# Will this change to a Trainium2 kernel pass its check?

The kernel runs 3 model parts in a row (unet, mamba780, pythia1b) on the 8 cores of one Trainium2 chip. It is written with Tile and Bass and kept as a source tree under src/, which a build step joins into one file. The check builds it, runs it in the instruction-level simulator with the race detector on, and compares the outputs with a reference. The source before the change passes.

## The change

~~~diff
--- a/src/common/consts.py
+++ b/src/common/consts.py
@@ -30,6 +30,7 @@
     g.affine_select(out=by_group, in_=by_group, compare_op=OP.not_equal, fill=1.0, base=0, pattern=[[0, 4], [-1, 4], [0, 8]], channel_multiplier=1)
     g.memset(s.identf[:], 0.0)
     diagonal(nc, s.identf[:], 128, 1.0)
+    g.memset(s.ones[:], 1.0)
     g.memset(s.mhalf[:], -0.5)
     g.memset(s.epsc[:, 0:1], 0.0)
     g.memset(s.epsc[:, 1:2], 1e-6)
@@ -49,7 +50,6 @@
 def third(k):
     nc, s = k.nc, k.s
     g = nc.gpsimd
-    g.memset(s.ones[:], 1.0)
     g.memset(s.onesf[:], 1.0)
     g.memset(s.negmask[:], 0.0)
     g.affine_select(out=s.negmask[:], in_=s.negmask[:], compare_op=OP.is_ge, fill=NEG, base=0, pattern=[[1, 128]], channel_multiplier=-1)
--- a/src/common/exchange.py
+++ b/src/common/exchange.py
@@ -1,6 +1,6 @@
 from contextlib import contextmanager
 from src.common.types import GROUP
-LOCAL = 2
+LOCAL = 3
 @contextmanager
 def opened(k, outs, pieces):
     with k.tc.collective(replica_groups=GROUP, shared_outs=outs, sems=pieces + LOCAL) as cc:
--- a/src/common/stream.py
+++ b/src/common/stream.py
@@ -6,11 +6,17 @@
         for dst, src in parts:
             k.nc.sync.dma_start(out=dst, in_=src).then_inc(k.ring[slot], 16)
         done[(k.ring[slot], 16 * len(parts))] = [tensor[:]]
-def now(k, name, loads, queue=None):
-    done, q = {}, queue or k.nc.sync
+def now(k, name, loads):
+    done = {}
     with k.tc.tile_critical(name=name, done=done):
-        for slot, tensor, parts in loads:
+        issue(k, done, loads)
+def start(k, x, vectors, weights):
+    done = {}
+    with k.tc.tile_critical(name="first_loads", done=done):
+        issue(k, done, x)
+        for slot, tensor, parts in vectors:
             for dst, src in parts:
-                q.dma_start(out=dst, in_=src).then_inc(k.ring[slot], 16)
+                k.nc.scalar.dma_start(out=dst, in_=src).then_inc(k.ring[slot], 16)
             done[(k.ring[slot], 16 * len(parts))] = [tensor[:]]
+        issue(k, done, weights, [(k.ring[slot], 16 * len(parts))])
 
--- /dev/null
+++ b/src/common/warm.py
@@ -0,0 +1,5 @@
+def warm(k, n, bank):
+    for _ in range(n):
+        m = k.nc.tensor.matmul(k.bank(bank), lhsT=k.s.ident[:], rhs=k.s.ones[:, 0:1].broadcast_to([128, 512]), start=True, stop=True)
+    m.then_inc(k.pe, 1)
+
--- a/src/loads.py
+++ b/src/loads.py
@@ -10,9 +10,10 @@
 def by_chunk(w, src):
     return [(w[:], src.rearrange("(c p) n -> p c n", p=128))]
 def start(k):
+    return [(0, k.s.xt, [(k.s.xt[:], k.i["unet_x"][:, :].rearrange("(a p) c -> p a c", p=128))])]
+def first(k):
     s, i = k.s, k.i
-    return [(0, s.xt, [(s.xt[:], i["unet_x"][:, :].rearrange("(a p) c -> p a c", p=128))]),
-            (1, s.wc1, taps(s.wc1, i["unet_w_c1"])),
+    return [(1, s.wc1, taps(s.wc1, i["unet_w_c1"])),
             (2, s.kn, [(s.kn[:], i["pythia1b_k_past"][:, 0].rearrange("b s e -> s b e"))])]
 def conv0(k):
     s, i = k.s, k.i
@@ -26,21 +27,18 @@
             (6, s.wo0, [(s.wo0[:], by_head[0])]), (7, s.wo1, [(s.wo1[:], by_head[1])])]
 def qkv(k):
     s, i = k.s, k.i
-    return [(8, s.wdt, repeated(s.wdt, i["mamba780_w_dt"][:, :])), (9, s.wu, repeated(s.wu, k.own(i["mamba780_w_u"][:, :], 384)))]
+    return [(8, s.wdt, repeated(s.wdt, i["mamba780_w_dt"][:, :])), (9, s.wu, repeated(s.wu, k.own(i["mamba780_w_u"][:, :], 384))),
+            (10, s.wbc, repeated(s.wbc, i["mamba780_w_u"][:, 3072:3328]))]
 def scores(k):
     s, i = k.s, k.i
-    return [(10, s.wbc, repeated(s.wbc, i["mamba780_w_u"][:, 3072:3328])), (11, s.wz, repeated(s.wz, i["mamba780_w_z"][:, :]))]
-def proj(k):
-    s, i = k.s, k.i
-    return [(0, s.wmo, by_chunk(s.wmo, i["mamba780_w_o"][:, :]))]
+    return [(11, s.wz, repeated(s.wz, i["mamba780_w_z"][:, :])), (3, s.pk, by_chunk(s.pk, i["pythia1b_w_k"][:, :])),
+            (4, s.pv, by_chunk(s.pv, i["pythia1b_w_v"][:, :])), (0, s.wmo, by_chunk(s.wmo, i["mamba780_w_o"][:, :]))]
 def project(k):
     s, i = k.s, k.i
-    return [(1, s.pup, by_chunk(s.pup, i["pythia1b_w_up"][:, :])), (3, s.pk, by_chunk(s.pk, i["pythia1b_w_k"][:, :]))]
+    return [(1, s.pup, by_chunk(s.pup, i["pythia1b_w_up"][:, :])), (2, s.po, by_chunk(s.po, i["pythia1b_w_o"][:, :]))]
 def tail(k):
     s, i = k.s, k.i
-    return [(4, s.pv, by_chunk(s.pv, i["pythia1b_w_v"][:, :])), (5, s.val, [(s.val[:], i["pythia1b_v_past"][:, 0].rearrange("b s e -> s b e"))])]
+    return [(5, s.val, [(s.val[:], i["pythia1b_v_past"][:, 0].rearrange("b s e -> s b e"))])]
 def down(k, first, last):
     return [(6 + n, k.s.pdown, [(k.s.pdown[:, 2 * n : 2 * n + 2, :], k.i["pythia1b_w_down"][256 * n : 256 * n + 256, :].rearrange("(c p) n -> p c n", p=128))]) for n in range(first, last)]
-def norm(k):
-    return [*down(k, 1, 4), (0, k.s.po, by_chunk(k.s.po, k.i["pythia1b_w_o"][:, :]))]
 
--- a/src/mamba/intake.py
+++ b/src/mamba/intake.py
@@ -2,27 +2,37 @@
 from src.common.types import FN, OP
 from src.mamba.config import CHUNKS, CUT, D, EPS, ORDER, OUT, T, UH
 def chunk(s, c):
-    return getattr(s, f"xf{c % 5}")[:, c // 5, :] if c < 10 else s.xe[:, c - 10, :]
+    return getattr(s, f"xf{c % 5}")[:, c // 5, :]
+def prepare(k):
+    g, s = k.nc.gpsimd, k.s
+    g.memset(s.sel5[:], 0.0)
+    g.affine_select(out=s.sel5[:], in_=s.sel5[:], compare_op=OP.not_equal, fill=1.0, base=0, pattern=[[-1, 5], [1, 128]], channel_multiplier=-5)
+    g.memset(s.u[:, :, UH - 3 : UH], 0.0)
+    g.memset(s.ones96[:], 1.0)
 def local_moves(k):
     nc, s = k.nc, k.s
-    nc.gpsimd.memset(s.u[:, :, UH - 3 : UH], 0.0)
-    nc.gpsimd.memset(s.ones96[:], 1.0)
-    for c in ORDER[0:10]:
-        n = 26 if c < 6 else 25
-        nc.sync.dma_start(out=s.xe[c // 2 : 5 * (n - 1) + c // 2 + 1 : 5, c % 2, :], in_=chunk(s, c)[0:n])
     nc.sync.dma_start(out=k.y0d[:, 1280:1536], in_=k.y0d[:, 0:256])
     mine = bass.ds(k.pid * OUT, OUT)
     nc.sync.dma_start(out=s.xres24[:], in_=k.y0d[CUT:T, mine])
     nc.sync.dma_start(out=s.xres[:], in_=k.y0d[0:T, mine].rearrange("(a p) c -> p a c", p=128))
     nc.sync.dma_start(out=k.o[0][:, :], in_=k.y0d[:, 0:1280])
+def repeat(k):
+    for n in range(2):
+        for a in range(5):
+            m = k.nc.tensor.matmul(k.bank(n, 128, T), lhsT=k.s.sel5[:, a, :], rhs=chunk(k.s, 2 * a + n)[0:26], start=a == 0, stop=a == 4)
+        m.then_inc(k.pe, 1)
 def gains(k):
     for i, c in enumerate(ORDER):
-        k.nc.vector.tensor_scalar(k.s.xg[:, c, :], chunk(k.s, c), k.s.gamf[:, c : c + 1], None, OP.mult).then_inc(k.dve, 1)
+        if c >= 10:
+            k.nc.vector.wait_ge(k.pe, i)
+        k.nc.vector.tensor_scalar(k.s.xg[:, c, :], chunk(k.s, c) if c < 10 else k.bank(c - 10, 128, T), k.s.gamf[:, c : c + 1], None, OP.mult).then_inc(k.dve, 1)
 def squares(k):
     for i, c in enumerate(ORDER):
         if i >= 4:
             k.nc.scalar.wait_ge(k.pe, i - 3)
-        k.nc.scalar.activation(k.s.sq[:, i % 4, :], chunk(k.s, c), FN.Square).then_inc(k.act, 1)
+        if c >= 10:
+            k.nc.scalar.wait_ge(k.dve, i + 1)
+        k.nc.scalar.activation(k.s.sq[:, i % 4, :], chunk(k.s, c) if c < 10 else k.bank(c - 10, 128, T), FN.Square).then_inc(k.act, 1)
 def summed(k, i):
     k.nc.tensor.wait_ge(k.act, i + 1)
     for tt in range(3):
--- a/src/mamba/plan.py
+++ b/src/mamba/plan.py
@@ -9,7 +9,7 @@
     *[(f"xf{n}", "late", 2560 + 1536 * n, (128, 2, 384), BF) for n in range(5)],
     *[(f"mgall{n}", "late", 6144 * (n % 2), (128, 8, 384), BF) for n in range(3)],
     ("xg", "act", 0, (128, 12, 384), BF),
-    ("xe", "act", 9216, (128, 2, 384), BF),
+    ("sel5", "act", 9216, (26, 5, 128), BF),
     ("act5", "act", 10752, (128, 5, 384), BF),
     ("gate", "act", 14592, (128, 3, 384), BF),
     ("rbc", "act", 16896, (128, 384), F32),
--- a/src/mamba/project.py
+++ b/src/mamba/project.py
@@ -4,9 +4,9 @@
 from src.mamba.config import CHUNKS, CUT, ORDER, T, TAIL, UH
 BANK = (4, 5, 0, 1, 4)
 CONV = (2, 7, 6, 2, 7)
-READY = (11, 12, 16, 18, 21)
+READY = (13, 14, 18, 20, 23)
 SCALED = (15, 16, 17, 18, 26)
-DONE = (19, 20, 22, 23, 25)
+DONE = (21, 22, 24, 25, 27)
 CONV_FREE = (0, 0, 0, 15, 16)
 def taps(k):
     for t in range(5):
@@ -28,6 +28,8 @@
             m = t.matmul(k.bank(CONV[n], 128, T), lhsT=s.dtap[:, n, j, :], rhs=s.u[:, n, UH - 3 + j : UH - 3 + j + T], start=j == 0, stop=j == 3)
         m.then_inc(k.pe, 1)
     for i, c in enumerate(ORDER):
+        if i == 10:
+            intake.repeat(k)
         t.wait_ge(k.dve, i + 1)
         last = [tile(0, c, i), tile(1, c, i), t.matmul(k.bank(6, 96, T), lhsT=s.wdt96[:, c, :], rhs=s.xg[:, c, :], start=i == 0, stop=i == CHUNKS - 1)]
         if i == CHUNKS - 1:
@@ -36,6 +38,7 @@
         if i:
             intake.summed(k, i - 1)
     intake.summed(k, CHUNKS - 1)
+    t.wait_ge(k.act, 12)
     whole(2)
     intake.spread(k)
     whole(3)
@@ -55,14 +58,14 @@
         v.wait_ge(k.pe, READY[n])
         v.tensor_mul(s.u[:, n, UH : UH + T], k.bank(BANK[n], 128, T), s.rbc[:]).then_inc(k.dve, 1)
     intake.gains(k)
-    intake.root(k, pe=15, dve=12)
+    intake.root(k, pe=17, dve=12)
     v.wait_ge(k.act, 13)
     v.tensor_mul(s.rem[:], k.bank(6, 96, T), s.rbc[0:96]).then_inc(k.dve, 1)
     for n in range(4):
         scaled(n)
     steps.running_sum(k, act=14, dve=18)
     scaled(4)
-    v.wait_ge(k.pe, 24)
+    v.wait_ge(k.pe, 26)
     v.tensor_tensor(s.gate24[:], k.bank(5, 128, 3 * TAIL).rearrange("p (n t) -> p n t", n=3), s.rbc[:, CUT:T].unsqueeze(1).broadcast_to([128, 3, TAIL]), OP.mult).then_inc(k.dve, 1)
 def scalar_engine(k):
     s, a = k.s, k.nc.scalar
@@ -70,7 +73,7 @@
         a.wait_ge(k.pe, DONE[n])
         a.activation(s.act5[:, n, :], k.bank(CONV[n], 128, T), FN.Silu).then_inc(k.act, 1)
     intake.squares(k)
-    a.wait_ge(k.pe, 17)
+    a.wait_ge(k.pe, 19)
     a.copy(s.rbc[:], k.bank(3, 128, T)).then_inc(k.act, 1)
     steps.positive(k, dve=14)
     for n in range(4):
@@ -80,10 +83,10 @@
     silu(4)
 def project(k, loads):
     s = k.s
-    x = [getattr(s, f"xf{n}")[:] for n in range(5)] + [s.xe[:]]
-    done = {(k.pe, 25): [s.wu[:], s.wbc[:], s.wz[:], s.wdt96[:], s.dtap[:], s.ones[:], s.identf[:], s.u[:], s.sq[:], s.rt[:], s.xg[:], *k.whole(*range(8))],
-            (k.act, 20): [*x, s.act5[:], s.gate24[:], s.dtv[:], s.sq[:], s.rbc[:], s.dtc[:], *k.whole(2, 6, 7)],
-            (k.dve, 27): [*x, s.xg[:], s.gamf[:], s.u[:], s.rem[:], s.run[:], s.parts[:], s.hi[:], s.rt[:], s.rbc[:], s.gate24[:], s.ones96[:], s.dtc[:], *k.whole(0, 4, 5, 6, 7)],
+    x = [getattr(s, f"xf{n}")[:] for n in range(5)] + [s.sel5[:]]
+    done = {(k.pe, 27): [*x, s.wu[:], s.wbc[:], s.wz[:], s.wdt96[:], s.dtap[:], s.ones[:], s.identf[:], s.u[:], s.sq[:], s.rt[:], s.xg[:], *k.whole(*range(8))],
+            (k.act, 20): [*x[:5], s.act5[:], s.gate24[:], s.dtv[:], s.sq[:], s.rbc[:], s.dtc[:], *k.whole(0, 2, 6, 7)],
+            (k.dve, 27): [*x[:5], s.xg[:], s.gamf[:], s.u[:], s.rem[:], s.run[:], s.parts[:], s.hi[:], s.rt[:], s.rbc[:], s.gate24[:], s.ones96[:], s.dtc[:], *k.whole(0, 4, 5, 6, 7)],
             (k.pool, 1): [s.rt[:], s.mhalf[:]]}
     with k.tc.tile_critical(name="mamba_project", done=done):
         stream.issue(k, done, loads, [(k.dve, 10)])
--- a/src/schedule.py
+++ b/src/schedule.py
@@ -9,8 +9,7 @@
         mamba(k)
         pythia(k)
 def unet(k):
-    stream.now(k, "first_loads", loads.start(k))
-    stream.now(k, "unet_vectors", vectors.residues(k), k.nc.scalar)
+    stream.start(k, loads.start(k), vectors.residues(k), loads.first(k))
     consts.first(k)
     consts.second(k)
     k.read_index()
@@ -30,8 +29,9 @@
     u_at.attend(k, loads.scores(k))
     steps.prepare(k)
     vectors.turn_pythia(k)
+    m_in.prepare(k)
     cache.turn_keys(k, 8, 12, (4, 5))
-    proj.output(k, loads.proj(k))
+    proj.output(k)
 def mamba(k):
     m_in.local_moves(k)
     m_pr.project(k, loads.project(k))
@@ -43,7 +43,7 @@
     ssd.gate(k, 2)
     ssd.grams(k)
 def pythia(k):
-    p_in.norm(k, loads.norm(k))
+    p_in.norm(k, loads.down(k, 1, 4))
     for a in range(2):
         ssd.pair(k, a)
         m_out.send(k, a)
--- a/src/unet/conv.py
+++ b/src/unet/conv.py
@@ -2,6 +2,7 @@
 from src.common.groupnorm import constants, scale_and_bias
 from src.common.types import FN, OP
 from src.common.vectors import UNET
+from src.common.warm import warm
 from src.unet.config import BIAS, SCALE, T, TAPS
 from src.unet.intake import pieces, silu
 ORDER = (1, 0, 2)
@@ -40,8 +41,8 @@
     h, out = pieces(k, src), pieces(k, dst)
     with exchange.opened(k, [p[:] for p in out], 5) as cc:
         used = [*constants(s), *k.whole(0, 2, 7)]
-        done = {(k.pe, 9): [w[:], *(p[:] for p in h), s.qsel[:], s.vrow_u[:], s.rsel[:], s.pb[:], *([s.ident[:], s.x0a[:], s.x0q[:], s.x0b[:]] if which else [])],
-                (k.pool, 1): used}
+        done = {(k.pe, 9): [w[:], *(p[:] for p in h), s.qsel[:], s.vrow_u[:], s.rsel[:], s.pb[:], *([s.x0a[:], s.x0q[:], s.x0b[:]] if which else [])],
+                (k.pe, 10): [s.ident[:], s.ones[:], *k.whole(6)], (k.pool, 1): used}
         if which:
             done |= {(k.dve, 12): [s.hla[:], *used], (k.act, 4): [s.hlb[:], s.x1a[:], s.x1b[:], s.pb[:], *used]}
         else:
@@ -52,6 +53,7 @@
             a.wait_ge(k.pe, 5)
             a.copy(s.pb[:], k.bank(2)).then_inc(k.act, 1)
             scale_and_bias(k, (1, k.bank(1, 128, 128), 6), (0, k.bank(0), 8), vg, vb, pe=8, dve=0, pool=0)
+            warm(k, 14, 6)
             if which:
                 a.wait_ge(k.pe, 7)
                 a.copy(s.x1b[:], k.bank(3, 32)).then_inc(k.act, 1)
--- a/src/unet/intake.py
+++ b/src/unet/intake.py
@@ -2,6 +2,7 @@
 from src.common.groupnorm import constants, scale_and_bias
 from src.common.types import FN
 from src.common.vectors import UNET, turn_residues
+from src.common.warm import warm
 from src.unet.config import BIAS, SCALE, T
 def pieces(k, which):
     return [getattr(k.s, f"h{which}{n}") for n in range(5)]
@@ -17,7 +18,7 @@
     out = pieces(k, "a")
     with exchange.opened(k, [p[:] for p in out], 5) as cc:
         used = [*constants(s), *k.whole(0, 2, 7)]
-        done = {(k.pe, 5): [s.xt[:], s.ident[:], s.vrow_u[:]], (k.act, 3): [s.x0a[:], s.x0b[:], s.x0q[:]], (k.act, 4): [s.hla[:]], (k.act, 5): [s.hlb[:], *used], (k.dve, 12): [*used, *k.whole(6)], (k.pool, 1): used}
+        done = {(k.pe, 5): [s.xt[:], s.vrow_u[:]], (k.pe, 6): [s.ident[:], s.ones[:], *k.whole(5)], (k.act, 3): [s.x0a[:], s.x0b[:], s.x0q[:]], (k.act, 4): [s.hla[:]], (k.act, 5): [s.hlb[:], *used], (k.dve, 12): [*used, *k.whole(6)], (k.pool, 1): used}
         with k.tc.tile_critical(name="unet_intake", done=done):
             for g in range(4):
                 m = t.matmul(k.bank(1, 128, 128)[32 * g : 32 * g + 32], lhsT=s.xt[:, g, 4:160:5], rhs=s.ident[:], start=True, stop=True)
@@ -34,6 +35,7 @@
                 nc.scalar.wait_ge(sem, count)
                 nc.scalar.copy(dst[:], src).then_inc(k.act, 1)
             scale_and_bias(k, (1, k.bank(1, 128, 128), 1), (0, k.bank(0), 2), UNET.index("g_r1"), UNET.index("b_r1"), pe=4, dve=0, pool=0, vectors=4)
+            warm(k, 18, 5)
             silu(k, (11, 12))
         exchange.gather(k, cc, exchange.channels(out, s.hla, s.hlb, T))
 
--- a/src/unet/plan.py
+++ b/src/unet/plan.py
@@ -31,9 +31,9 @@
     ("negm", "act", 39040, (128, 12), BF),
     ("rec", "act", 39072, (128, 12), F32),
     ("vaug", "act", 39168, (128, 4, 3, 66), BF),
-    ("y0a", "act", 33408, (128, 512), BF),
-    ("y0b", "act", 34432, (32, 512), BF),
-    ("y0tok", "act", 35456, (128, 4, 160), BF),
+    ("y0b", "w_unet", 12288, (32, 512), BF),
+    ("y0tok", "w_unet", 13312, (128, 4, 160), BF),
+    ("y0a", "w_unet", 14592, (128, 512), BF),
     ("pt0", "late", 2560, (128, 4, 512), BF),
     ("pt1", "late", 6656, (128, 4, 512), BF),
     ("mixtok0", "w_unet", 0, (128, 4, 64), BF),
--- a/src/unet/proj.py
+++ b/src/unet/proj.py
@@ -1,8 +1,8 @@
-from src.common import exchange, stream
+from src.common import exchange
 from src.common.types import OP
 from src.common.vectors import UNET
 from src.unet.config import T
-def output(k, loads):
+def output(k):
     nc, s = k.nc, k.s
     t, v, a = nc.tensor, nc.vector, nc.scalar
     steps = [(s.wos[:, i, :], s.mixs_all[:].rearrange("p r f -> p (r f)")[:, i * T : i * T + T]) for i in range(4)]
@@ -13,7 +13,6 @@
         done = {(k.pe, 2): [s.wos[:], s.wo0[:], s.wo1[:], s.mixs_all[:], s.mix0_all[:], s.mix1_all[:]], (k.pe, 5): [s.qsel[:], s.pb[:], s.ident[:]],
                 (k.dve, 1): [s.y0a[:]], (k.dve, 2): [s.y0b[:], s.x1a[:], s.x1b[:], s.uvec[:], *k.whole(0, 2)], (k.act, 3): [s.y0tok[:], s.pb[:], *k.whole(2, 4, 5)]}
         with k.tc.tile_critical(name="unet_proj", done=done):
-            stream.issue(k, done, loads, [(k.pe, 1)])
             for lo, hi in ((0, 4), (4, 12), (12, 20)):
                 for n in range(lo, hi):
                     m = t.matmul(k.bank(2)[32 * (n % 4) : 32 * (n % 4) + 32], lhsT=steps[n][0][:, 4:160:5], rhs=steps[n][1], start=n < 4, stop=n >= 16)
~~~

## Review

The diff moves y0b, y0tok and y0a in src/unet/plan.py from region act to region w_unet at 12288 to 15616. This look asks which tiles are placed in w_unet, with which offsets, in which files, and where the region itself gets its size.

~~~text
$ grep -rnE 'w_unet|"late", [0-9]|y0a|y0b|y0tok' src
src/mamba/plan.py:9:    *[(f"xf{n}", "late", 2560 + 1536 * n, (128, 2, 384), BF) for n in range(5)],
src/mamba/plan.py:10:    *[(f"mgall{n}", "late", 6144 * (n % 2), (128, 8, 384), BF) for n in range(3)],
src/mamba/plan.py:32:    ("xres24", "late", 10240, (24, 192), BF),
src/mamba/plan.py:33:    ("ones96", "late", 10624, (96, 384), F32),
src/pythia/plan.py:3:    ("pdown", "w_unet", 0, (128, 8, 2048), BF),
src/pythia/plan.py:17:    ("hwm", "w_unet", 32768, (128, 16, 24), F32),
src/common/arena.py:5:    "w_unet": (0, 34560),
src/common/consts.py:16:    ("ga", "late", 10752, (128, 128), F32),
src/common/consts.py:17:    ("gb", "late", 11264, (128, 128), F32),
src/common/consts.py:18:    ("gind", "late", 11776, (4, 128), F32),
src/unet/proj.py:14:                (k.dve, 1): [s.y0a[:]], (k.dve, 2): [s.y0b[:], s.x1a[:], s.x1b[:], s.uvec[:], *k.whole(0, 2)], (k.act, 3): [s.y0tok[:], s.pb[:], *k.whole(2, 4, 5)]}
src/unet/proj.py:30:            for tile, (y, x1, ps) in enumerate(((s.y0a, s.x1a, k.bank(0)), (s.y0b, s.x1b, k.bank(1, 32)))):
src/unet/proj.py:35:                m = t.matmul(k.bank(4, 128, 128, g * 128), lhsT=s.y0a[:, g * 128 : g * 128 + 128], rhs=s.ident[:], start=True, stop=True)
src/unet/proj.py:39:                m = t.matmul(k.bank(5, 128, 32, 32 * g), lhsT=s.y0b[:, g * 128 : g * 128 + 128], rhs=s.ident[0:32, 0:32], start=True, stop=True)
src/unet/proj.py:41:            tok = s.y0tok[:].rearrange("p g (m r) -> p g r m", r=5)
src/unet/proj.py:48:        exchange.gather(k, cc, [*exchange.channels(xf, s.y0a, s.y0b, 384), (rows, s.y0tok[:], "R p a c -> S p a (R c)", None)])
src/unet/plan.py:3:    ("wc1", "w_unet", 0, (128, 3, 10, 160), BF),
src/unet/plan.py:4:    ("wc2", "w_unet", 9600, (128, 3, 10, 160), BF),
src/unet/plan.py:5:    ("wqkv", "w_unet", 19200, (128, 10, 576), BF),
src/unet/plan.py:6:    ("wo0", "w_unet", 30720, (64, 8, 160), BF),
src/unet/plan.py:7:    ("wo1", "late", 0, (64, 8, 160), BF),
src/unet/plan.py:8:    ("wos", "w_unet", 33280, (64, 4, 160), BF),
src/unet/plan.py:11:    ("mix0_all", "w_unet", 4096, (64, 8, 512), BF),
src/unet/plan.py:34:    ("y0a", "act", 33408, (128, 512), BF),
src/unet/plan.py:35:    ("y0b", "act", 34432, (32, 512), BF),
src/unet/plan.py:36:    ("y0tok", "act", 35456, (128, 4, 160), BF),
src/unet/plan.py:37:    ("pt0", "late", 2560, (128, 4, 512), BF),
src/unet/plan.py:38:    ("pt1", "late", 6656, (128, 4, 512), BF),
src/unet/plan.py:39:    ("mixtok0", "w_unet", 0, (128, 4, 64), BF),
src/unet/plan.py:40:    ("mixtok1", "w_unet", 512, (128, 4, 64), BF),
src/unet/plan.py:41:    ("mixtoks", "w_unet", 1024, (128, 2, 64), BF),
src/unet/plan.py:42:    ("mix0", "w_unet", 1280, (64, 512), BF),
src/unet/plan.py:43:    ("mix1", "w_unet", 2304, (64, 512), BF),
src/unet/plan.py:44:    ("mixs", "w_unet", 3328, (64, 256), BF),
~~~

The last result listed w_unet as 34560 bytes at src/common/arena.py:5, mix0_all at 4096 with 8192 bytes, so it ends at 12288, just where the new y0b begins. src/unet/proj.py:13 also names mix1_all and mixs_all, which the pattern did not place. This look asks where src/unet/plan.py places those two and whether they cover 12288 to 15616.

~~~text
$ cat -n src/unet/plan.py | sed -n '1,50p'
1	from src.common.types import BF, F32
2	TENSORS = [
3	    ("wc1", "w_unet", 0, (128, 3, 10, 160), BF),
4	    ("wc2", "w_unet", 9600, (128, 3, 10, 160), BF),
5	    ("wqkv", "w_unet", 19200, (128, 10, 576), BF),
6	    ("wo0", "w_unet", 30720, (64, 8, 160), BF),
7	    ("wo1", "late", 0, (64, 8, 160), BF),
8	    ("wos", "w_unet", 33280, (64, 4, 160), BF),
9	    *[(f"ha{n}", "act", 2048 * n, (128, 2, 512), BF) for n in range(5)],
10	    *[(f"hb{n}", "act", 10240 + 2048 * n, (128, 2, 512), BF) for n in range(5)],
11	    ("mix0_all", "w_unet", 4096, (64, 8, 512), BF),
12	    ("mix1_all", "act", 10240, (64, 8, 512), BF),
13	    ("mixs_all", "act", 18432, (64, 8, 256), BF),
14	    ("x1a", "act", 22528, (128, 512), F32),
15	    ("x1b", "act", 24576, (32, 512), F32),
16	    ("x0a", "act", 26624, (128, 512), BF),
17	    ("x0b", "act", 27648, (32, 512), BF),
18	    ("x0q", "act", 28672, (128, 128), BF),
19	    ("hla", "act", 28928, (128, 512), BF),
20	    ("hlb", "act", 29952, (32, 512), BF),
21	    ("pb", "act", 30976, (128, 512), BF),
22	    ("qtmp", "act", 30976, (64, 256), F32),
23	    ("nrm", "act", 32000, (128, 32), F32),
24	    ("xt", "act", 32128, (128, 4, 160), BF),
25	    ("q0", "act", 33408, (65, 512), BF),
26	    ("q1", "act", 34432, (65, 512), BF),
27	    ("qs", "act", 35456, (65, 256), BF),
28	    ("k0", "act", 35968, (65, 512), BF),
29	    ("k1", "act", 36992, (65, 512), BF),
30	    ("ks", "act", 38016, (65, 512), BF),
31	    ("negm", "act", 39040, (128, 12), BF),
32	    ("rec", "act", 39072, (128, 12), F32),
33	    ("vaug", "act", 39168, (128, 4, 3, 66), BF),
34	    ("y0a", "act", 33408, (128, 512), BF),
35	    ("y0b", "act", 34432, (32, 512), BF),
36	    ("y0tok", "act", 35456, (128, 4, 160), BF),
37	    ("pt0", "late", 2560, (128, 4, 512), BF),
38	    ("pt1", "late", 6656, (128, 4, 512), BF),
39	    ("mixtok0", "w_unet", 0, (128, 4, 64), BF),
40	    ("mixtok1", "w_unet", 512, (128, 4, 64), BF),
41	    ("mixtoks", "w_unet", 1024, (128, 2, 64), BF),
42	    ("mix0", "w_unet", 1280, (64, 512), BF),
43	    ("mix1", "w_unet", 2304, (64, 512), BF),
44	    ("mixs", "w_unet", 3328, (64, 256), BF),
45	]
~~~

Neither mix1_all nor mixs_all lies in w_unet (src/unet/plan.py:12-13 put both in act), so they do not cover the range. The new y0 tiles overlap wc2 at 9600 to 19200, and pdown from 0. Hazards: y0 against wc2 and pdown, sel5 in act, ones earlier, shifted counts, LOCAL, banks. This look asks how src/common/arena.py turns shared bytes into ordering or refusal.

~~~text
$ cat -n src/common/arena.py | sed -n '1,60p'
1	from types import SimpleNamespace
2	from src.common.types import BF, F32, P
3	TOTAL = 212480
4	ZONES = {
5	    "w_unet": (0, 34560),
6	    "w_mamba": (34560, 36256),
7	    "w_pythia": (70816, 77824),
8	    "late": (148640, 12288),
9	    "const": (160928, 10752),
10	    "act": (171680, 40800),
11	}
12	SIZE = {BF: 2, F32: 4}
13	def width(shape, dtype):
14	    n = SIZE[dtype]
15	    for d in shape[1:]:
16	        n *= d
17	    return n
18	def place(nc, plans):
19	    nc.alloc_sbuf_tensor("slab_head", [P, 8], F32)
20	    base = nc.sbuf_base + (-nc.sbuf_base) % 128
21	    nc.alloc_sbuf_tensor("slab", [P, (TOTAL + 128) // 4], F32)
22	    s = SimpleNamespace()
23	    for name, zone, offset, shape, dtype in (row for plan in plans for row in plan):
24	        start, size = ZONES[zone]
25	        assert offset % 32 == 0 and offset + width(shape, dtype) <= size, (name, offset, width(shape, dtype), size)
26	        setattr(s, name, nc.alloc_sbuf_tensor_at(name, list(shape), dtype, offset=base + start + offset))
27	    return s
28	def banks(nc):
29	    out = []
30	    for b in (0, 2):
31	        pair = nc.alloc_psum_tensor(f"bank{b}", [P, 1024], F32)
32	        out += [(pair, 0), (pair, 512)]
33	    return out + [(nc.alloc_psum_tensor(f"bank{b}", [P, 512], F32), 0) for b in range(4, 8)]
~~~

src/common/arena.py:18-27 places tensors at fixed addresses and asserts only alignment and zone size, so it does not refuse overlaps. Offsets 12288, 13312 and 14592 are multiples of 32 and fit. The first grep showed src/unet/proj.py as writer and reader of y0. This look asks which counts release y0a, y0b, y0tok and mix0_all.

~~~text
$ cat -n src/unet/proj.py | sed -n '1,50p'
1	from src.common import exchange, stream
2	from src.common.types import OP
3	from src.common.vectors import UNET
4	from src.unet.config import T
5	def output(k, loads):
6	    nc, s = k.nc, k.s
7	    t, v, a = nc.tensor, nc.vector, nc.scalar
8	    steps = [(s.wos[:, i, :], s.mixs_all[:].rearrange("p r f -> p (r f)")[:, i * T : i * T + T]) for i in range(4)]
9	    steps += [(w[:, r, :], mix[:, r, :]) for w, mix in ((s.wo0, s.mix0_all), (s.wo1, s.mix1_all)) for r in range(8)]
10	    xf = [getattr(s, f"xf{n}") for n in range(5)]
11	    rows = k.y0d[:, 0:1280].rearrange("(a p) c -> p a c", p=128)
12	    with exchange.opened(k, [*(p[:] for p in xf), rows], 6) as cc:
13	        done = {(k.pe, 2): [s.wos[:], s.wo0[:], s.wo1[:], s.mixs_all[:], s.mix0_all[:], s.mix1_all[:]], (k.pe, 5): [s.qsel[:], s.pb[:], s.ident[:]],
14	                (k.dve, 1): [s.y0a[:]], (k.dve, 2): [s.y0b[:], s.x1a[:], s.x1b[:], s.uvec[:], *k.whole(0, 2)], (k.act, 3): [s.y0tok[:], s.pb[:], *k.whole(2, 4, 5)]}
15	        with k.tc.tile_critical(name="unet_proj", done=done):
16	            stream.issue(k, done, loads, [(k.pe, 1)])
17	            for lo, hi in ((0, 4), (4, 12), (12, 20)):
18	                for n in range(lo, hi):
19	                    m = t.matmul(k.bank(2)[32 * (n % 4) : 32 * (n % 4) + 32], lhsT=steps[n][0][:, 4:160:5], rhs=steps[n][1], start=n < 4, stop=n >= 16)
20	                if hi == 20:
21	                    m.then_inc(k.pe, 1)
22	                for n in range(lo, hi):
23	                    for q in range(4):
24	                        m = t.matmul(k.bank(0)[32 * q : 32 * q + 32], lhsT=steps[n][0][:, q:160:5], rhs=steps[n][1], start=n == 0, stop=n == 19)
25	            m.then_inc(k.pe, 1)
26	            a.wait_ge(k.pe, 1)
27	            a.copy(s.pb[:], k.bank(2)).then_inc(k.act, 1)
28	            t.wait_ge(k.act, 1)
29	            t.matmul(k.bank(1, 32), lhsT=s.qsel[:], rhs=s.pb[:], start=True, stop=True).then_inc(k.pe, 1)
30	            for tile, (y, x1, ps) in enumerate(((s.y0a, s.x1a, k.bank(0)), (s.y0b, s.x1b, k.bank(1, 32)))):
31	                v.wait_ge(k.pe, 2 + tile)
32	                v.scalar_tensor_tensor(y[:], ps, s.uvec[0 : ps.shape[0], UNET.index("b_o"), tile : tile + 1], x1[:], OP.add, OP.add).then_inc(k.dve, 1)
33	            t.wait_ge(k.dve, 1)
34	            for g in range(4):
35	                m = t.matmul(k.bank(4, 128, 128, g * 128), lhsT=s.y0a[:, g * 128 : g * 128 + 128], rhs=s.ident[:], start=True, stop=True)
36	            m.then_inc(k.pe, 1)
37	            t.wait_ge(k.dve, 2)
38	            for g in range(4):
39	                m = t.matmul(k.bank(5, 128, 32, 32 * g), lhsT=s.y0b[:, g * 128 : g * 128 + 128], rhs=s.ident[0:32, 0:32], start=True, stop=True)
40	            m.then_inc(k.pe, 1)
41	            tok = s.y0tok[:].rearrange("p g (m r) -> p g r m", r=5)
42	            a.wait_ge(k.pe, 4)
43	            for g in range(4):
44	                m = a.copy(tok[:, g, 0:4, :], k.bank(4, 128, 128, g * 128).rearrange("p (r m) -> p r m", r=4))
45	            m.then_inc(k.act, 1)
46	            a.wait_ge(k.pe, 5)
47	            a.copy(tok[:, :, 4, :], k.bank(5, 128, 128).rearrange("p (g m) -> p g m", g=4)).then_inc(k.act, 1)
48	        exchange.gather(k, cc, [*exchange.channels(xf, s.y0a, s.y0b, 384), (rows, s.y0tok[:], "R p a c -> S p a (R c)", None)])
~~~

src/unet/proj.py:19 and 24 read mix1_all through the steps built at line 9, and line 13 lists it under pe 2; lines 32 and 43-47 write the y0 tiles. The diff's sel5 is at act 9216 with 5 * 128 * 2 = 1280 bytes, ending at 10496, past mix1_all's start at 10240: a strong hazard if prepare runs before unet_proj. This look asks which calls stand between the attention and proj.output in src/schedule.py.

~~~text
$ cat -n src/schedule.py | sed -n '1,70p'
1	from src import loads
2	from src.common import consts, stream, vectors
3	from src.mamba import intake as m_in, output as m_out, project as m_pr, ssd, steps, tail as m_tail
4	from src.pythia import cache, heads, intake as p_in, output as p_out
5	from src.unet import attention as u_at, conv, intake as u_in, proj, qkv as u_qkv
6	def run(k):
7	    with k.tc.manual_schedule():
8	        unet(k)
9	        mamba(k)
10	        pythia(k)
11	def unet(k):
12	    stream.now(k, "first_loads", loads.start(k))
13	    stream.now(k, "unet_vectors", vectors.residues(k), k.nc.scalar)
14	    consts.first(k)
15	    consts.second(k)
16	    k.read_index()
17	    stream.now(k, "unet_biases", vectors.heads(k))
18	    u_in.intake(k)
19	    conv.first(k, loads.conv0(k))
20	    stream.now(k, "mamba_vectors", vectors.mamba(k))
21	    consts.third(k)
22	    vectors.turn_heads(k)
23	    cache.turn_keys(k, 0, 4, (4, 5))
24	    conv.second(k, loads.conv1(k))
25	    stream.now(k, "pythia_vectors", vectors.pythia(k))
26	    vectors.turn_mamba(k)
27	    m_pr.taps(k)
28	    cache.turn_keys(k, 4, 8, (4, 5))
29	    u_qkv.project(k, loads.qkv(k))
30	    u_at.attend(k, loads.scores(k))
31	    steps.prepare(k)
32	    vectors.turn_pythia(k)
33	    cache.turn_keys(k, 8, 12, (4, 5))
34	    proj.output(k, loads.proj(k))
35	def mamba(k):
36	    m_in.local_moves(k)
37	    m_pr.project(k, loads.project(k))
38	    m_tail.tail(k, loads.tail(k))
39	    ssd.gate(k, 0)
40	    m_out.tail(k, loads.down(k, 0, 1))
41	    p_in.receive(k)
42	    ssd.gate(k, 1)
43	    ssd.gate(k, 2)
44	    ssd.grams(k)
45	def pythia(k):
46	    p_in.norm(k, loads.norm(k))
47	    for a in range(2):
48	        ssd.pair(k, a)
49	        m_out.send(k, a)
50	    m_out.part(k, 0)
51	    ssd.pair(k, 2)
52	    m_out.send(k, 2)
53	    heads.heads(k)
54	    p_in.residual(k)
55	    p_out.down(k)
56	    m_out.part(k, 1)
57	    m_out.part(k, 2)
58	    p_out.finish(k)
59	    m_out.finish(k)
~~~

The diff's prepare also fills u and ones96 early. This look asks where src/mamba/plan.py places u, sel5's predecessor xe and ones96, so that each early fill can be set against tiles still in use.

~~~text
$ cat -n src/mamba/plan.py | sed -n '1,50p'
1	from src.common.types import BF, F32
2	TENSORS = [
3	    ("wz", "w_mamba", 0, (128, 12, 384), BF),
4	    ("wmo", "w_mamba", 9216, (128, 24, 192), BF),
5	    ("wu", "w_mamba", 18432, (128, 12, 384), BF),
6	    ("wbc", "w_mamba", 27648, (128, 12, 256), BF),
7	    ("wdt", "w_mamba", 33792, (128, 12, 6), BF),
8	    ("wdt96", "w_mamba", 33952, (128, 12, 96), BF),
9	    *[(f"xf{n}", "late", 2560 + 1536 * n, (128, 2, 384), BF) for n in range(5)],
10	    *[(f"mgall{n}", "late", 6144 * (n % 2), (128, 8, 384), BF) for n in range(3)],
11	    ("xg", "act", 0, (128, 12, 384), BF),
12	    ("xe", "act", 9216, (128, 2, 384), BF),
13	    ("act5", "act", 10752, (128, 5, 384), BF),
14	    ("gate", "act", 14592, (128, 3, 384), BF),
15	    ("rbc", "act", 16896, (128, 384), F32),
16	    ("parts", "act", 18432, (96, 384), BF),
17	    ("vdt", "act", 19200, (128, 3, 384), BF),
18	    ("gt", "act", 21504, (128, 768), BF),
19	    ("mloc", "act", 23040, (128, 3, 384), BF),
20	    ("xres", "act", 25344, (128, 3, 192), BF),
21	    ("y1", "act", 26496, (128, 3, 192), BF),
22	    ("u", "act", 27648, (128, 5, 400), BF),
23	    ("sq", "act", 31648, (128, 4, 384), BF),
24	    ("dtv", "act", 34720, (96, 384), F32),
25	    ("run", "act", 36256, (96, 384), F32),
26	    ("rem", "act", 37792, (96, 384), F32),
27	    ("hi", "act", 39328, (96, 384), BF),
28	    ("rt", "act", 40096, (128, 8), F32),
29	    ("dtt", "act", 40128, (128, 3, 6), F32),
30	    ("pexp", "act", 40224, (96, 6, 24), BF),
31	    ("gate24", "act", 40512, (128, 3, 24), F32),
32	    ("xres24", "late", 10240, (24, 192), BF),
33	    ("ones96", "late", 10624, (96, 384), F32),
34	    ("g24", "act", 27648, (128, 3, 24), BF),
35	    ("ex24", "act", 27808, (128, 3, 6, 24), BF),
36	    ("m24", "act", 28672, (128, 3, 6, 24), BF),
37	    ("w24", "act", 29536, (128, 3, 24), F32),
38	    ("q24", "act", 29824, (128, 3, 24), BF),
39	    ("mg24", "act", 29984, (128, 3, 24), BF),
40	    ("ss24", "act", 30144, (1, 24), F32),
41	    ("mg24all", "act", 30240, (128, 8, 72), BF),
42	    ("ss24all", "act", 31392, (8, 24), F32),
43	    ("y1t", "act", 31488, (24, 192), BF),
44	    ("r24", "act", 31872, (24, 2), F32),
45	    ("dx", "act", 27648, (128, 2, 768), BF),
46	    ("mm", "act", 30720, (128, 2, 768), BF),
47	    ("wtmp", "act", 33792, (128, 384), F32),
48	    ("msq", "act", 35328, (128, 384), BF),
49	    ("ssrow", "act", 36096, (128, 3), F32),
50	    ("ssall", "act", 36128, (128, 8, 3), F32),
~~~

The schedule shows attend at line 30 and proj.output at line 34, with the diff's prepare between; sel5[:, 4, :] at act 10240 to 10496 falls on mix1_all[:, 0, 0:128], and u and ones96 overlap x0b, hla, hlb and pt1. This look asks where mix1_all is written and released in src/.

~~~text
$ grep -rnE 'mix1_all|mix0_all|f"mix|pt1|f"pt|UH =|\bUH,|mixs_all|def gather|def channels' src
src/mamba/config.py:9:UH = 16
src/common/exchange.py:19:def gather(k, cc, moves):
src/common/exchange.py:23:def channels(pieces, a, b, cols):
src/unet/proj.py:8:    steps = [(s.wos[:, i, :], s.mixs_all[:].rearrange("p r f -> p (r f)")[:, i * T : i * T + T]) for i in range(4)]
src/unet/proj.py:9:    steps += [(w[:, r, :], mix[:, r, :]) for w, mix in ((s.wo0, s.mix0_all), (s.wo1, s.mix1_all)) for r in range(8)]
src/unet/proj.py:13:        done = {(k.pe, 2): [s.wos[:], s.wo0[:], s.wo1[:], s.mixs_all[:], s.mix0_all[:], s.mix1_all[:]], (k.pe, 5): [s.qsel[:], s.pb[:], s.ident[:]],
src/unet/plan.py:11:    ("mix0_all", "w_unet", 4096, (64, 8, 512), BF),
src/unet/plan.py:12:    ("mix1_all", "act", 10240, (64, 8, 512), BF),
src/unet/plan.py:13:    ("mixs_all", "act", 18432, (64, 8, 256), BF),
src/unet/plan.py:38:    ("pt1", "late", 6656, (128, 4, 512), BF),
src/unet/attention.py:17:        self.pt = {"s": s.pt0, 0: s.pt1, 1: s.pt0}
src/unet/attention.py:92:    with exchange.opened(k, [s.mixs_all[:], s.mix0_all[:], s.mix1_all[:]], 3) as cc:
src/unet/attention.py:93:        every = [*(x[:] for x in (*hd.q.values(), *hd.k.values(), *hd.tok.values(), s.pt0, s.pt1, s.negm, s.vaug, s.ident, s.rec, s.vu))]
src/unet/attention.py:101:        exchange.gather(k, cc, [(dst[:], src[:], "R p f -> S p R f", None) for dst, src in ((s.mixs_all, s.mixs), (s.mix0_all, s.mix0), (s.mix1_all, s.mix1))])
~~~

src/unet/attention.py:101 gathers mix1_all and src/unet/proj.py:19 and 24 read it later; UH is 16. With prepare between, the sel5 fill lands on bytes still to be read. This look asks what the docs say of a read of bytes that another tensor has overwritten, and whether the build or the simulator reports it.

~~~text
$ grep -rnE '([Uu]ninit|unwritten|never written|stale|overwritten|clobber|last writ|other tensor|another tensor|overlap)' docs
(library or docs, not printed)
~~~

The last result pointed to the Tile page, docs/trainium-docs/programming-models/02-tile.md line 154, in its part on sections with done=: two tensors that alloc_sbuf_tensor_at put on shared bytes with different names are aliases (a tensor whose SBTensorHandle the kernel builds itself is not), and Tile orders the accesses to them, outside section bodies and at the edges of those bodies, as if they touched the same bytes of a single tensor. This look asks whether the reading of an overwritten alias is refused, or only ordered.

~~~text
$ cat -n docs/trainium-docs/programming-models/02-tile.md | sed -n '140,175p'
(library or docs, not printed)
~~~

The Tile page gives the alias rule at line 154, while what a read after an aliasing write brings is still open. This look asks where the libraries under lib/concourse speak of unwritten or dead bytes being read, so that the outcome can be named.

~~~text
$ grep -rnE '(uninitiali[sz]ed|[Uu]nwritten|never written|overlap.kill|not written|no longer (live|hold)|belongs to|killed|stale)' lib/concourse
(library or docs, not printed)
~~~

The lines read of the Tile page speak of ordering accesses to aliases outside section bodies and at the edges of those bodies, and name no refusal of a read after an alias's write; the words searched in lib/concourse brought no simulator rule in the lines shown. The decision between a bad read and wrong values is open. This look asks whether a library line names a check on a read of another tensor's bytes.

~~~text
$ grep -rnE '(overwritten by|[Ii]nvalid read|[Rr]ead of (an?|another|dead|invalid|unini)|buffer liveness|dead (buffer|tensor|memory)|use.after|(live|owner|valid)[a-z_]* (tensor|buffer|memloc|memory location)|(memory|buffer|tensor) (was|is) (invalid|overwritten|reused)|poison|shadow)' lib/concourse
(library or docs, not printed)
~~~

The last result showed lines on a poison fill at allocation in lib/concourse/bass_interp.py, and parameters named shadow at lib/concourse/race_detector.pyi lines 214 and 230; no line shown named a check on another tensor's bytes. This look asks whether the race detector stub itself describes such a read.

~~~text
$ grep -rnE '(uninit|overwr|another|other|alias|wrote|written|class |kill|owner|reads? )' lib/concourse/race_detector.pyi
(library or docs, not printed)
~~~

The race detector stub lines did not show a rule for a read of another tensor's bytes, so the name of the failure is a judgement. The printed offsets do show sel5 on live bytes of mix1_all. The moved waits, the LOCAL value, the ring slots and the warm matmuls stay open. What does the check report for the changed kernel?

## Verdict

1. The change replaces xe by sel5 at act 9216, and m_in.prepare fills it before proj.output. The old code wrote xe in local_moves (diff), which src/schedule.py:36 calls after proj.output at line 34.
2. sel5 is (26, 5, 128) in BF: 5 * 128 * 2 = 1280 bytes, so it ends at 9216 + 1280 = 10496. mix1_all starts at act 10240 (src/unet/plan.py:12). On partitions 0 to 25, sel5[:, 4, :] covers mix1_all[:, 0, 0:128].
3. src/unet/attention.py:101 gathers mix1_all in attend; src/unet/proj.py:9 and 17-24 read it in proj.output. The fill now stands between them. src/common/arena.py:25 asserts alignment and zone size, not overlap. By line 154 of the Tile page, in its part on sections with done=, Tile orders accesses to such aliases outside section bodies and at the edges of those bodies, so the order is likely gather, fill, read. That is likely no race, but the matmuls then read sel5's zeros and ones. This hazard fires.
4. y0b 12288-13312, y0tok 13312-14592 and y0a 14592-15616 start at or after the end of mix0_all, 4096 + 8192 = 12288, and clear wo0 at 30720: closed against those two. Overlaps with wc2 and pdown are likely ordered as aliases; open, weighed low.
5. The shifted pe counts, bank reuse, LOCAL = 3, ring slots, ones and warm were not opened; open, weighed below step 3.
6. Those bytes now belong to another tensor, so a bad read is likely reported; otherwise the values would be wrong.

Forecast: bad read.

## The check

~~~text
tile_stack_unet_mamba780_pythia1b.py: 33 modules, 1478 lines
E   concourse.bass_interp.WorkerFailure: Worker process crashed during simulation: 1 (exit code 1), 2 (exit code 1), 3 (exit code 1), 4 (exit code 1), 5 (exit code 1), 6 (exit code 1), 7 (exit code 1), 8 (exit code 1)
E   Worker 1 raised RuntimeError: Attempt to read data for sbuf tensor timed_kernel/mix1_all_144 (id: 58) accessed memory that's potentially conflicting with
E     - timed_kernel/sel5_192 (debug: Some(OpDebugInfo(OpDebugInfoData { op_name: None, tensorizer_id: None, filename: Some("tile_stack_unet_mamba780_pythia1b.py"), lineno: Some(1301), bass_funcname: Some("common_arena__place"), kernel_name: Some("test_tile_stack_unet_mamba780_pythia1b:timed_kernel"), 
E    [len(self.mem_ids) = 184]
E   caused by RuntimeError: in instruction I-1578: OpDebugInfo(OpDebugInfoData { op_name: None, tensorizer_id: None, filename: Some("tile_stack_unet_mamba780_pythia1b.py"), lineno: Some(1151), bass_funcname: Some("unet_proj__output"), kernel_name: Some("test_tile_stack_unet_mamba780_pythia1b:timed_kernel"), 
E   (The other workers' errors are in this exception's `raised`, and on stderr.)
1 failed
~~~

## Finding the cause

The check showed a read of mix1_all in unet_proj__output on bytes last written through sel5, so the judged name holds. A new place for sel5 must stay free until its last reader is done. This look asks where src/mamba/project.py reads sel5, and which counts and listed tiles cover it.

~~~text
$ cat -n src/mamba/project.py | sed -n '1,80p'
1	from src.common import stream
2	from src.common.types import FN, OP
3	from src.mamba import intake, steps
4	from src.mamba.config import CHUNKS, CUT, ORDER, T, TAIL, UH
5	BANK = (4, 5, 0, 1, 4)
6	CONV = (2, 7, 6, 2, 7)
7	READY = (13, 14, 18, 20, 23)
8	SCALED = (15, 16, 17, 18, 26)
9	DONE = (21, 22, 24, 25, 27)
10	CONV_FREE = (0, 0, 0, 15, 16)
11	def taps(k):
12	    for t in range(5):
13	        for j in range(4):
14	            k.nc.gpsimd.tensor_scalar(k.s.dtap[:, t, j, :], k.s.ident[:], k.s.vm[:, 4 * t + j : 4 * t + j + 1], None, OP.mult)
15	def tensor_engine(k):
16	    s, t = k.s, k.nc.tensor
17	    def tile(n, c, i):
18	        w, at = (s.wu, 128 * n) if n < 3 else (s.wbc, 128 * (n - 3))
19	        return t.matmul(k.bank(BANK[n], 128, T), lhsT=w[:, c, at : at + 128], rhs=s.xg[:, c, :], start=i == 0, stop=i == CHUNKS - 1)
20	    def whole(n):
21	        for i, c in enumerate(ORDER):
22	            m = tile(n, c, i)
23	        m.then_inc(k.pe, 1)
24	    def conv(n):
25	        t.wait_ge(k.dve, SCALED[n])
26	        t.wait_ge(k.act, CONV_FREE[n])
27	        for j in range(4):
28	            m = t.matmul(k.bank(CONV[n], 128, T), lhsT=s.dtap[:, n, j, :], rhs=s.u[:, n, UH - 3 + j : UH - 3 + j + T], start=j == 0, stop=j == 3)
29	        m.then_inc(k.pe, 1)
30	    for i, c in enumerate(ORDER):
31	        if i == 10:
32	            intake.repeat(k)
33	        t.wait_ge(k.dve, i + 1)
34	        last = [tile(0, c, i), tile(1, c, i), t.matmul(k.bank(6, 96, T), lhsT=s.wdt96[:, c, :], rhs=s.xg[:, c, :], start=i == 0, stop=i == CHUNKS - 1)]
35	        if i == CHUNKS - 1:
36	            for m in last:
37	                m.then_inc(k.pe, 1)
38	        if i:
39	            intake.summed(k, i - 1)
40	    intake.summed(k, CHUNKS - 1)
41	    t.wait_ge(k.act, 12)
42	    whole(2)
43	    intake.spread(k)
44	    whole(3)
45	    conv(0), conv(1)
46	    t.wait_ge(k.dve, SCALED[0])
47	    whole(4)
48	    conv(2), conv(3)
49	    t.wait_ge(k.dve, SCALED[1])
50	    for n in range(3):
51	        for i, c in enumerate(ORDER):
52	            m = t.matmul(k.bank(5, 128, TAIL, TAIL * n), lhsT=s.wz[:, c, 128 * n : 128 * n + 128], rhs=s.xg[:, c, CUT:T], start=i == 0, stop=i == CHUNKS - 1)
53	    m.then_inc(k.pe, 1)
54	    conv(4)
55	def vector_engine(k):
56	    s, v = k.s, k.nc.vector
57	    def scaled(n):
58	        v.wait_ge(k.pe, READY[n])
59	        v.tensor_mul(s.u[:, n, UH : UH + T], k.bank(BANK[n], 128, T), s.rbc[:]).then_inc(k.dve, 1)
60	    intake.gains(k)
61	    intake.root(k, pe=17, dve=12)
62	    v.wait_ge(k.act, 13)
63	    v.tensor_mul(s.rem[:], k.bank(6, 96, T), s.rbc[0:96]).then_inc(k.dve, 1)
64	    for n in range(4):
65	        scaled(n)
66	    steps.running_sum(k, act=14, dve=18)
67	    scaled(4)
68	    v.wait_ge(k.pe, 26)
69	    v.tensor_tensor(s.gate24[:], k.bank(5, 128, 3 * TAIL).rearrange("p (n t) -> p n t", n=3), s.rbc[:, CUT:T].unsqueeze(1).broadcast_to([128, 3, TAIL]), OP.mult).then_inc(k.dve, 1)
70	def scalar_engine(k):
71	    s, a = k.s, k.nc.scalar
72	    def silu(n):
73	        a.wait_ge(k.pe, DONE[n])
74	        a.activation(s.act5[:, n, :], k.bank(CONV[n], 128, T), FN.Silu).then_inc(k.act, 1)
75	    intake.squares(k)
76	    a.wait_ge(k.pe, 19)
77	    a.copy(s.rbc[:], k.bank(3, 128, T)).then_inc(k.act, 1)
78	    steps.positive(k, dve=14)
79	    for n in range(4):
80	        silu(n)
~~~

The diff lists sel5 under pe 27 through x, and the lines printed call repeat at i == 10, before the eleventh chunk, so its last read precedes the end of mamba_project. The first grep put pdown over w_unet from 0 to 32768. This look asks where pdown, wc2, sel5, ones96 and prepare stand in the changed tree.

~~~text
$ grep -rnE 'pdown|wc2|sel5|ones96|prepare\(|"w_unet"|s\.ga\b|s\.gb\b|gind|down\(k, [0-9]' src
src/mamba/intake.py:6:def prepare(k):
src/mamba/intake.py:8:    g.memset(s.sel5[:], 0.0)
src/mamba/intake.py:9:    g.affine_select(out=s.sel5[:], in_=s.sel5[:], compare_op=OP.not_equal, fill=1.0, base=0, pattern=[[-1, 5], [1, 128]], channel_multiplier=-5)
src/mamba/intake.py:11:    g.memset(s.ones96[:], 1.0)
src/mamba/intake.py:22:            m = k.nc.tensor.matmul(k.bank(n, 128, T), lhsT=k.s.sel5[:, a, :], rhs=chunk(k.s, 2 * a + n)[0:26], start=a == 0, stop=a == 4)
src/mamba/project.py:86:    x = [getattr(s, f"xf{n}")[:] for n in range(5)] + [s.sel5[:]]
src/mamba/project.py:89:            (k.dve, 27): [*x[:5], s.xg[:], s.gamf[:], s.u[:], s.rem[:], s.run[:], s.parts[:], s.hi[:], s.rt[:], s.rbc[:], s.gate24[:], s.ones96[:], s.dtc[:], *k.whole(0, 4, 5, 6, 7)],
src/mamba/plan.py:12:    ("sel5", "act", 9216, (26, 5, 128), BF),
src/mamba/plan.py:33:    ("ones96", "late", 10624, (96, 384), F32),
src/mamba/steps.py:3:def prepare(k):
src/mamba/steps.py:18:    v.tensor_tensor_scan(s.run[:], s.ones96[:], s.rem[:], 0.0, OP.mult, OP.add).then_inc(k.dve, 1)
src/pythia/output.py:8:        done = {(k.pe, 1): [s.pdown[:], s.hid[:], s.po[:], s.mixk[:]], (k.dve, 1): [s.part[:], *k.whole(7)]}
src/pythia/output.py:12:                    t.matmul(k.bank(7, 128, B, B * n), lhsT=s.pdown[:, c, 128 * n : 128 * n + 128], rhs=s.hid[:, c, :], start=n == 0 and c == 0, stop=False, skip_group_check=True)
src/pythia/plan.py:3:    ("pdown", "w_unet", 0, (128, 8, 2048), BF),
src/pythia/plan.py:17:    ("hwm", "w_unet", 32768, (128, 16, 24), F32),
src/schedule.py:30:    steps.prepare(k)
src/schedule.py:32:    m_in.prepare(k)
src/schedule.py:40:    m_out.tail(k, loads.down(k, 0, 1))
src/schedule.py:46:    p_in.norm(k, loads.down(k, 1, 4))
src/common/arena.py:5:    "w_unet": (0, 34560),
src/common/consts.py:18:    ("gind", "late", 11776, (4, 128), F32),
src/common/consts.py:28:    g.memset(s.gind[:], 0.0)
src/common/consts.py:29:    by_group = s.gind[:].rearrange("g (a b c) -> g a b c", a=4, b=4)
src/common/consts.py:38:    nc.tensor.matmul(k.bank(7, 128, 128), lhsT=s.gind[:], rhs=s.gind[:], start=True, stop=True)
src/common/consts.py:39:    nc.vector.tensor_scalar(s.ga[:], k.bank(7, 128, 128), 1.0 / 40, None, OP.mult)
src/common/consts.py:40:    nc.vector.tensor_scalar(s.gb[:], k.bank(7, 128, 128), 1.0 / 160, None, OP.mult)
src/common/groupnorm.py:18:    parts = [(k.s.ga, n[:, MV : MV + 3 : 2]), (k.s.gb, n[:, MV + 3 : MV + 6 : 2])]
src/common/groupnorm.py:41:    return [s.nrm[:], s.uvec[:], s.ga[:], s.gb[:], s.mhalf[:], s.identf[:], s.epsc[:]]
src/unet/plan.py:3:    ("wc1", "w_unet", 0, (128, 3, 10, 160), BF),
src/unet/plan.py:4:    ("wc2", "w_unet", 9600, (128, 3, 10, 160), BF),
src/unet/plan.py:5:    ("wqkv", "w_unet", 19200, (128, 10, 576), BF),
src/unet/plan.py:6:    ("wo0", "w_unet", 30720, (64, 8, 160), BF),
src/unet/plan.py:8:    ("wos", "w_unet", 33280, (64, 4, 160), BF),
src/unet/plan.py:11:    ("mix0_all", "w_unet", 4096, (64, 8, 512), BF),
src/unet/plan.py:34:    ("y0b", "w_unet", 12288, (32, 512), BF),
src/unet/plan.py:35:    ("y0tok", "w_unet", 13312, (128, 4, 160), BF),
src/unet/plan.py:36:    ("y0a", "w_unet", 14592, (128, 512), BF),
src/unet/plan.py:39:    ("mixtok0", "w_unet", 0, (128, 4, 64), BF),
src/unet/plan.py:40:    ("mixtok1", "w_unet", 512, (128, 4, 64), BF),
src/unet/plan.py:41:    ("mixtoks", "w_unet", 1024, (128, 2, 64), BF),
(46 lines in all)
~~~

The result showed sel5 written at src/mamba/intake.py:8-9, read at line 22, and pdown loaded by the calls at src/schedule.py:40 and 46, after mamba_project; w_unet past y0a, from 15616, held wc2 before. This look asks whether repeat, gains, squares and the pad fills of u agree with the counts and with a move of sel5.

~~~text
$ cat -n src/mamba/intake.py | sed -n '1,60p'
1	import concourse.bass as bass
2	from src.common.types import FN, OP
3	from src.mamba.config import CHUNKS, CUT, D, EPS, ORDER, OUT, T, UH
4	def chunk(s, c):
5	    return getattr(s, f"xf{c % 5}")[:, c // 5, :]
6	def prepare(k):
7	    g, s = k.nc.gpsimd, k.s
8	    g.memset(s.sel5[:], 0.0)
9	    g.affine_select(out=s.sel5[:], in_=s.sel5[:], compare_op=OP.not_equal, fill=1.0, base=0, pattern=[[-1, 5], [1, 128]], channel_multiplier=-5)
10	    g.memset(s.u[:, :, UH - 3 : UH], 0.0)
11	    g.memset(s.ones96[:], 1.0)
12	def local_moves(k):
13	    nc, s = k.nc, k.s
14	    nc.sync.dma_start(out=k.y0d[:, 1280:1536], in_=k.y0d[:, 0:256])
15	    mine = bass.ds(k.pid * OUT, OUT)
16	    nc.sync.dma_start(out=s.xres24[:], in_=k.y0d[CUT:T, mine])
17	    nc.sync.dma_start(out=s.xres[:], in_=k.y0d[0:T, mine].rearrange("(a p) c -> p a c", p=128))
18	    nc.sync.dma_start(out=k.o[0][:, :], in_=k.y0d[:, 0:1280])
19	def repeat(k):
20	    for n in range(2):
21	        for a in range(5):
22	            m = k.nc.tensor.matmul(k.bank(n, 128, T), lhsT=k.s.sel5[:, a, :], rhs=chunk(k.s, 2 * a + n)[0:26], start=a == 0, stop=a == 4)
23	        m.then_inc(k.pe, 1)
24	def gains(k):
25	    for i, c in enumerate(ORDER):
26	        if c >= 10:
27	            k.nc.vector.wait_ge(k.pe, i)
28	        k.nc.vector.tensor_scalar(k.s.xg[:, c, :], chunk(k.s, c) if c < 10 else k.bank(c - 10, 128, T), k.s.gamf[:, c : c + 1], None, OP.mult).then_inc(k.dve, 1)
29	def squares(k):
30	    for i, c in enumerate(ORDER):
31	        if i >= 4:
32	            k.nc.scalar.wait_ge(k.pe, i - 3)
33	        if c >= 10:
34	            k.nc.scalar.wait_ge(k.dve, i + 1)
35	        k.nc.scalar.activation(k.s.sq[:, i % 4, :], chunk(k.s, c) if c < 10 else k.bank(c - 10, 128, T), FN.Square).then_inc(k.act, 1)
36	def summed(k, i):
37	    k.nc.tensor.wait_ge(k.act, i + 1)
38	    for tt in range(3):
39	        m = k.nc.tensor.matmul(k.bank(7, 128, 1, tt), lhsT=k.s.sq[:, i % 4, 128 * tt : 128 * tt + 128], rhs=k.s.ones[:, 0:1], start=i == 0 and tt == 0, stop=i == CHUNKS - 1,
40	                               skip_group_check=True)
41	    m.then_inc(k.pe, 1)
42	def root(k, pe, dve):
43	    k.nc.vector.wait_ge(k.pe, pe)
44	    k.nc.vector.tensor_scalar(k.s.rt[:, 0:3], k.bank(7, 128, 3), 1.0 / D, EPS, OP.mult, OP.add).then_inc(k.dve, 1)
45	    k.nc.gpsimd.wait_ge(k.dve, dve + 1)
46	    k.nc.gpsimd.tensor_tensor(k.s.rt[:, 4:7], k.s.rt[:, 0:3], k.s.mhalf[:].broadcast_to([128, 3]), OP.pow).then_inc(k.pool, 1)
47	def spread(k):
48	    k.nc.tensor.wait_ge(k.pool, 1)
49	    for tt in range(3):
50	        m = k.nc.tensor.matmul(k.bank(3, 128, 128, 128 * tt), lhsT=k.s.rt[:, 4 + tt : 5 + tt].broadcast_to([128, 128]), rhs=k.s.identf[:], start=True, stop=True)
51	    m.then_inc(k.pe, 1)
~~~

The message names which tensors conflict. This look asks what check.log prints of the conflict.

~~~text
$ grep -rnE 'conflicting with|sel5|accessed memory|I-1578' check.log
17:RuntimeError: in instruction I-1578: OpDebugInfo(OpDebugInfoData { op_name: None, tensorizer_id: None, filename: Some("tile_stack_unet_mamba780_pythia1b.py"), lineno: Some(1151), bass_funcname: Some("unet_proj__output"), kernel_name: Some("test_tile_stack_unet_mamba780_pythia1b:tim
33:RuntimeError: Attempt to read data for sbuf tensor timed_kernel/mix1_all_144 (id: 58) accessed memory that's potentially conflicting with
37:RuntimeError: in instruction I-1578: OpDebugInfo(OpDebugInfoData { op_name: None, tensorizer_id: None, filename: Some("tile_stack_unet_mamba780_pythia1b.py"), lineno: Some(1151), bass_funcname: Some("unet_proj__output"), kernel_name: Some("test_tile_stack_unet_mamba780_pythia1b:tim
53:RuntimeError: Attempt to read data for sbuf tensor timed_kernel/mix1_all_144 (id: 58) accessed memory that's potentially conflicting with
57:RuntimeError: in instruction I-1578: OpDebugInfo(OpDebugInfoData { op_name: None, tensorizer_id: None, filename: Some("tile_stack_unet_mamba780_pythia1b.py"), lineno: Some(1151), bass_funcname: Some("unet_proj__output"), kernel_name: Some("test_tile_stack_unet_mamba780_pythia1b:tim
73:RuntimeError: Attempt to read data for sbuf tensor timed_kernel/mix1_all_144 (id: 58) accessed memory that's potentially conflicting with
77:RuntimeError: in instruction I-1578: OpDebugInfo(OpDebugInfoData { op_name: None, tensorizer_id: None, filename: Some("tile_stack_unet_mamba780_pythia1b.py"), lineno: Some(1151), bass_funcname: Some("unet_proj__output"), kernel_name: Some("test_tile_stack_unet_mamba780_pythia1b:tim
93:RuntimeError: Attempt to read data for sbuf tensor timed_kernel/mix1_all_144 (id: 58) accessed memory that's potentially conflicting with
97:RuntimeError: in instruction I-1578: OpDebugInfo(OpDebugInfoData { op_name: None, tensorizer_id: None, filename: Some("tile_stack_unet_mamba780_pythia1b.py"), lineno: Some(1151), bass_funcname: Some("unet_proj__output"), kernel_name: Some("test_tile_stack_unet_mamba780_pythia1b:tim
113:RuntimeError: Attempt to read data for sbuf tensor timed_kernel/mix1_all_144 (id: 58) accessed memory that's potentially conflicting with
117:RuntimeError: in instruction I-1578: OpDebugInfo(OpDebugInfoData { op_name: None, tensorizer_id: None, filename: Some("tile_stack_unet_mamba780_pythia1b.py"), lineno: Some(1151), bass_funcname: Some("unet_proj__output"), kernel_name: Some("test_tile_stack_unet_mamba780_pythia1b:ti
133:RuntimeError: Attempt to read data for sbuf tensor timed_kernel/mix1_all_144 (id: 58) accessed memory that's potentially conflicting with
[cut]
~~~

The intake lines showed repeat reading sel5 at src/mamba/intake.py:22 with counts that agree with src/mamba/project.py, and the check's message printed above names mix1_all and sel5 as the conflicting pair. Does the kernel pass when sel5 lies right behind y0a in w_unet?

The message names a read of mix1_all in unet_proj__output on bytes last written through sel5. src/mamba/plan.py:12 places sel5 at act 9216 with 5 * 128 * 2 = 1280 bytes, so it ends at 10496; src/unet/plan.py:12 starts mix1_all at act 10240. src/unet/attention.py:101 gathers mix1_all in attend (src/schedule.py:29). Then m_in.prepare (src/schedule.py:32), which the change put before proj.output, fills sel5 through src/mamba/intake.py:8-9, and the matmuls of src/unet/proj.py read mix1_all[:, 0, 0:128]. In w_unet, y0a ends at 14592 + 1024 = 15616. The bytes 15616 to 16896 held wc2 and later take pdown, whose loads (src/schedule.py:40 and 46) follow mamba_project, the reader of sel5.

~~~diff
--- a/src/mamba/plan.py
+++ b/src/mamba/plan.py
@@ -9,7 +9,7 @@
     *[(f"xf{n}", "late", 2560 + 1536 * n, (128, 2, 384), BF) for n in range(5)],
     *[(f"mgall{n}", "late", 6144 * (n % 2), (128, 8, 384), BF) for n in range(3)],
     ("xg", "act", 0, (128, 12, 384), BF),
-    ("sel5", "act", 9216, (26, 5, 128), BF),
+    ("sel5", "w_unet", 15616, (26, 5, 128), BF),
     ("act5", "act", 10752, (128, 5, 384), BF),
     ("gate", "act", 14592, (128, 3, 384), BF),
     ("rbc", "act", 16896, (128, 384), F32),
~~~

The conflict between mix1_all and sel5 should be gone, because sel5 then shares bytes with wc2 before it and pdown after it. The kernel likely passes; the parts of the change that were not read, such as the warm matmuls and the new load order, could still bring a second fault.

~~~text
tile_stack_unet_mamba780_pythia1b.py: 33 modules, 1478 lines
Relative error of output 0 in the simulator: 3.061e-03
Relative error of output 1 in the simulator: 4.607e-03
Relative error of output 2 in the simulator: 5.397e-03
1 passed
~~~

## Why

In src/mamba/plan.py the change placed sel5 at act 9216; its 1280 bytes end at 10496, past the start of mix1_all at act 10240 in src/unet/plan.py. The gather in src/unet/attention.py fills mix1_all, then m_in.prepare fills sel5, then the matmuls of proj.output read mix1_all. The check stopped in unet_proj__output and named mix1_all and sel5. Moving sel5 alone to w_unet 15616, with the early fill kept, made the kernel pass, which bears out the shared bytes as the cause.

In these versions, filling sel5 on bytes of mix1_all between its gather and its read failed, while filling xe on such bytes after proj.output, or filling sel5 early on bytes outside mix1_all, held.

Read before the verdict: src/unet/plan.py:1-50, src/common/arena.py:1-60, src/unet/proj.py:1-50, src/schedule.py:1-70, src/mamba/plan.py:1-50, docs/trainium-docs/programming-models/02-tile.md:140-175.
